# Will this change to a Trainium2 kernel pass its check?

The kernel runs 3 model parts in a row (vitl, musicgen, llama1b) on the 8 cores of one Trainium2 chip. It is written with Tile and Bass and kept as a source tree under src/, which a build step joins into one file. The check builds it, runs it in the instruction-level simulator with the race detector on, and compares the outputs with a reference. The source before the change passes.

## The change

~~~diff
--- a/src/schedule.py
+++ b/src/schedule.py
@@ -90,7 +90,7 @@
     consts.fill(k, 4, 2, v.wo[:, 0:512])
     vitl_attn.divide(k, v, 1)
     own[0].sums()
-    k.stream.some(3, "load_w1", behind=[first.recv[1]], depth=3)
+    k.stream.some(2, "load_w1", behind=[first.recv[1]], depth=3)
     vitl_attn.turn(k, v, 1)
     own[0].scales()
     fold.biases(k, "vitl_fold_out", [vitl_mlp.products(v)], 3)
@@ -127,7 +127,7 @@
     mg_prepare.scale(k, m, "wk", "g_a", range(4))
     consts.fill(k, 3, 3, v.wo[:, 0:512])
     out[0].sums()
-    k.stream.some(4, "load_w2", behind=[first.recv[1]], depth=3)
+    k.stream.some(2, "load_w2", behind=[first.recv[1]], depth=3)
     consts.fill(k, 2, 3, v.wo[:, 0:512])
     out[0].scales()
     consts.fill(k, 2, 3, v.wo[:, 0:512])
@@ -167,7 +167,7 @@
     mg_prepare.scale(k, m, "cq", "g_c")
     merging.some(3, 0)
     own[0].sums()
-    k.stream.some(5, "load_w3", behind=[first.recv[1]], depth=3)
+    k.stream.some(2, "load_w3", behind=[first.recv[1]], depth=3)
     consts.fill(k, 2, 3)
     own[0].scales()
     consts.fill(k, 2, 3)
@@ -196,21 +196,21 @@
     cross[0].open()
     cross[0].sums()
     fold.products(k, "mg_fold_m", mg_prepare.products(m, "mlp"), 3)
-    k.stream.some(4, "load_w4", behind=[first.recv[1]], depth=3)
+    k.stream.some(2, "load_w4", behind=[first.recv[1]], depth=3)
     cross[0].scales()
     fold.biases(k, "mg_fold_m_out", mg_prepare.products(m, "mlp"), 3)
     cross[0].normalize()
     cross[0].leave()
     x.normed(first)
+    mg_prepare.scale(k, m, "up", "g_m", range(5))
     mg_attn.divide(k, m, 1)
     mg_attn.turn(k, m, 1)
     mg_attn.weigh(k, m, 1)
     mg_attn.project(k, m, 1)
     x.scatter_half(second)
-    mg_prepare.scale(k, m, "up", "g_m")
+    mg_prepare.scale(k, m, "up", "g_m", range(5, 8))
     cross[0].low()
     consts.preload(k, F.Gelu_apprx_tanh)
-    merging.some(3, 0)
     mg_mlp.up(k, m, 0)
     k.stream.some(9, "load_c5", behind=[first.hT])
     seen()
@@ -228,9 +228,9 @@
     result.sums()
     llama_rows.leave(k, l)
     x.gather(4, l.odd, l.xT)
+    merging.some(len(merging.units), 0)
     mg_cross.query(k, m, 1)
     mg_cross.peaks(k, m, 1)
-    merging.some(len(merging.units), 0)
     mg_cross.divide(k, m, 1)
     mg_cross.turn(k, m, 1)
     mg_cross.weigh(k, m, 1)
~~~

## Review

The diff changes counts passed to k.stream.some, splits mg_prepare.scale for "up" so that tiles 0 to 4 come earlier, drops one merging.some(3, 0) and moves the last merging.some up in src/schedule.py. This look reads lines 40 to 118 of that file, through the first hunk: what are first and merging, and what does the surrounding order look like?

~~~text
$ cat -n src/schedule.py | sed -n '40,118p'
40	        stages(k, v, m, l, outs)
41	    k.x.close()
42	def stages(k, v, m, l, outs):
43	    merging = llama_merge.Merging(k, l)
44	    enter(k, v, m, l)
45	    out = vitl(k, v, m, l, merging)
46	    musicgen(k, v, m, l, merging, out)
47	    llama1b(k, v, m, l, merging, outs)
48	def enter(k, v, m, l):
49	    x, (first, second) = k.x, k.half
50	    vitl_enter.load(k, v)
51	    k.first.load(k.nc.scalar)
52	    v.cols.load(k.nc.scalar)
53	    vitl_enter.load_biases(k, v)
54	    consts.build(k)
55	    mine, theirs, last = v.loads(), m.loads(), l.loads()
56	    k.stream.plan([*mine, *theirs[:9]])
57	    for both in (last[0:2], last[2:4]):
58	        k.stream.by_turns(both)
59	    k.stream.plan([*theirs[9:], *last[4:]])
60	    k.stream.some(3, "load_first")
61	    k.gains.load(k.nc.sync)
62	    consts.preload(k, F.Exp)
63	    vitl_enter.scales(k, v)
64	    k.first.spread(7)
65	    for w in k.half:
66	        vitl_enter.leave(k, v, w.h)
67	        x.normed(w)
68	    llama_merge.diagonals(k, l)
69	    consts.rest(k)
70	    v.cols.spread(6)
71	    consts.fill(k, 7, 1, v.wk[:, 0:4, :])
72	    vitl_enter.heads(k, v, 0)
73	    k.stream.some(12, "load_entry", behind=[second.hT])
74	    vitl_enter.heads(k, v, 1)
75	def vitl(k, v, m, l, merging):
76	    x, (first, second) = k.x, k.half
77	    own = [vitl_own.attention(k, v, h) for h in (0, 1)]
78	    out = [vitl_own.result(k, v, h) for h in (0, 1)]
79	    vitl_attn.peaks(k, v, 0)
80	    consts.fill(k, 8, 4, v.wk[:, 0:4, :])
81	    vitl_attn.divide(k, v, 0)
82	    vitl_attn.turn(k, v, 0)
83	    vitl_attn.weigh(k, v, 0)
84	    vitl_attn.project(k, v, 0)
85	    x.scatter_half(first)
86	    vitl_attn.peaks(k, v, 1)
87	    own[0].open()
88	    k.gains.spread(3)
89	    fold.products(k, "vitl_fold", [vitl_mlp.products(v)], 3)
90	    consts.fill(k, 4, 2, v.wo[:, 0:512])
91	    vitl_attn.divide(k, v, 1)
92	    own[0].sums()
93	    k.stream.some(3, "load_w1", behind=[first.recv[1]], depth=3)
94	    vitl_attn.turn(k, v, 1)
95	    own[0].scales()
96	    fold.biases(k, "vitl_fold_out", [vitl_mlp.products(v)], 3)
97	    vitl_mlp.prepare(k, v)
98	    vitl_attn.weigh(k, v, 1)
99	    own[0].normalize()
100	    own[0].leave()
101	    x.normed(first)
102	    vitl_attn.project(k, v, 1)
103	    x.scatter_half(second)
104	    own[0].low()
105	    mg_prepare.source_flip(k, m)
106	    vitl_mlp.scale(k, v)
107	    consts.preload(k, F.Sigmoid)
108	    fold.products(k, "mg_fold", mg_prepare.products(m, "attn"), 3)
109	    fold.biases(k, "mg_fold_out", mg_prepare.products(m, "attn"), 3)
110	    mg_prepare.source(k, m)
111	    own[1].open()
112	    consts.fill(k, 8, 2, v.wo[:, 0:512])
113	    vitl_mlp.up(k, v, 0)
114	    k.stream.some(7, "load_c2", behind=[first.hT])
115	    own[1].sums()
116	    vitl_mlp.down(k, v, 0, (0,))
117	    mg_prepare.scale(k, m, "wq", "g_a", range(4))
118	    vitl_mlp.down(k, v, 0, (1,))
~~~

The stages are printed at src/schedule.py lines 42 to 47 and the stream.plan order at lines 55 to 59; first and second are halves of k.half; merging is llama_merge.Merging. The bodies of k.stream.some are not shown. This look, through the second and third hunks to the start of the fourth, asks in which order the later some calls and the merging calls stand.

~~~text
$ cat -n src/schedule.py | sed -n '118,197p'
118	    vitl_mlp.down(k, v, 0, (1,))
119	    x.scatter_half(first)
120	    own[1].scales()
121	    own[1].normalize()
122	    own[1].leave()
123	    x.normed(second)
124	    mg_prepare.scale(k, m, "wq", "g_a", range(4, 8))
125	    own[1].low()
126	    out[0].open()
127	    mg_prepare.scale(k, m, "wk", "g_a", range(4))
128	    consts.fill(k, 3, 3, v.wo[:, 0:512])
129	    out[0].sums()
130	    k.stream.some(4, "load_w2", behind=[first.recv[1]], depth=3)
131	    consts.fill(k, 2, 3, v.wo[:, 0:512])
132	    out[0].scales()
133	    consts.fill(k, 2, 3, v.wo[:, 0:512])
134	    out[0].normalize()
135	    out[0].leave()
136	    x.normed(first)
137	    mg_prepare.scale(k, m, "wk", "g_a", range(4, 8))
138	    vitl_mlp.up(k, v, 1)
139	    fold.products(k, "mg_fold_c", mg_prepare.products(m, "cross"), 3)
140	    mg_prepare.scale(k, m, "wv", "g_a")
141	    fold.biases(k, "mg_fold_c_out", mg_prepare.products(m, "cross"), 3)
142	    consts.preload(k, F.Exp)
143	    consts.fill(k, 3, 3, v.wo[:, 0:512])
144	    return out[1]
145	def musicgen(k, v, m, l, merging, out):
146	    x, (first, second) = k.x, k.half
147	    own = [mg_own.attention(k, h, v.y[h]) for h in (0, 1)]
148	    cross = [mg_own.cross(k, h) for h in (0, 1)]
149	    result = mg_own.result(k, 0)
150	    mg_attn.heads(k, m, 0)
151	    k.stream.some(7, "load_c3", behind=[first.hT])
152	    k.pool_after(first.hT)
153	    seen = x.gather_rows(6, v.y[0], first.rows, 24, hold=True)
154	    mg_attn.peaks(k, m, 0)
155	    vitl_mlp.down_pe(k, v, 1, (0,))
156	    mg_attn.divide(k, m, 0)
157	    mg_attn.turn(k, m, 0)
158	    vitl_mlp.down_out(k, v, 1, (0,))
159	    mg_attn.weigh(k, m, 0)
160	    mg_attn.project(k, m, 0)
161	    vitl_mlp.down_pe(k, v, 1, (1,))
162	    x.scatter_half(first)
163	    vitl_mlp.down_out(k, v, 1, (1,))
164	    x.scatter_half(second)
165	    out.open()
166	    own[0].open()
167	    mg_prepare.scale(k, m, "cq", "g_c")
168	    merging.some(3, 0)
169	    own[0].sums()
170	    k.stream.some(5, "load_w3", behind=[first.recv[1]], depth=3)
171	    consts.fill(k, 2, 3)
172	    own[0].scales()
173	    consts.fill(k, 2, 3)
174	    own[0].normalize()
175	    own[0].leave()
176	    x.normed(first)
177	    out.sums()
178	    own[0].low()
179	    merging.some(3, 0)
180	    out.scales()
181	    merging.some(2, 0)
182	    out.normalize()
183	    out.leave()
184	    x.normed(second)
185	    mg_cross.query(k, m, 0)
186	    k.stream.some(7, "load_c4", behind=[first.hT])
187	    mg_cross.peaks(k, m, 0)
188	    merging.some(2, 1)
189	    mg_cross.divide(k, m, 0)
190	    mg_cross.turn(k, m, 0)
191	    mg_cross.weigh(k, m, 0)
192	    mg_cross.project(k, m, 0)
193	    mg_attn.heads(k, m, 1)
194	    x.scatter_half(first)
195	    mg_attn.peaks(k, m, 1)
196	    cross[0].open()
197	    cross[0].sums()
~~~

From the name k.stream.some in the diff: which file defines the methods some, plan and by_turns, and which lines call them over the whole of src?

~~~text
$ grep -rnE 'def some|def by_turns|def plan|stream\.|class Stream|class Merging|def loads' src
src/vitl/plan.py:25:    def loads(self):
src/musicgen/plan.py:21:    def loads(self):
src/schedule.py:56:    k.stream.plan([*mine, *theirs[:9]])
src/schedule.py:58:        k.stream.by_turns(both)
src/schedule.py:59:    k.stream.plan([*theirs[9:], *last[4:]])
src/schedule.py:60:    k.stream.some(3, "load_first")
src/schedule.py:73:    k.stream.some(12, "load_entry", behind=[second.hT])
src/schedule.py:93:    k.stream.some(3, "load_w1", behind=[first.recv[1]], depth=3)
src/schedule.py:114:    k.stream.some(7, "load_c2", behind=[first.hT])
src/schedule.py:130:    k.stream.some(4, "load_w2", behind=[first.recv[1]], depth=3)
src/schedule.py:151:    k.stream.some(7, "load_c3", behind=[first.hT])
src/schedule.py:170:    k.stream.some(5, "load_w3", behind=[first.recv[1]], depth=3)
src/schedule.py:186:    k.stream.some(7, "load_c4", behind=[first.hT])
src/schedule.py:199:    k.stream.some(4, "load_w4", behind=[first.recv[1]], depth=3)
src/schedule.py:215:    k.stream.some(9, "load_c5", behind=[first.hT])
src/schedule.py:244:    k.stream.some(len(k.stream.parts), "load_last", behind=[l.xT], depth=4)
src/common/stream.py:4:class Stream:
src/common/stream.py:8:    def plan(self, loads):
src/common/stream.py:10:    def by_turns(self, loads):
src/common/stream.py:13:    def some(self, n, name, behind=(), depth=DEPTH):
src/common/vectors.py:11:    def loads(self):
src/llama1b/merge.py:22:class Merging:
src/llama1b/merge.py:26:    def some(self, n, half):
src/llama1b/plan.py:33:    def loads(self):
~~~

The grep shows the Stream class in src/common/stream.py and each call of some. The four counts in the diff become 2, which loads 1, 2, 3 and 2 fewer parts, so 8 fewer before load_last. This look asks how some takes parts from the plan.

~~~text
$ cat -n src/common/stream.py | sed -n '1,60p'
1	RING = 12
2	RUN = 1024
3	DEPTH = 8
4	class Stream:
5	    def __init__(self, core):
6	        self.core, self.next, self.parts = core, 0, []
7	        self.ring = [core.tc.alloc_semaphore(f"load{i}") for i in range(RING)]
8	    def plan(self, loads):
9	        self.parts += [(tensor, *part) for tensor, source in loads for part in in_runs(tensor, source)]
10	    def by_turns(self, loads):
11	        parts = [[(tensor, *part) for part in in_runs(tensor, source)] for tensor, source in loads]
12	        self.parts += [part for turn in zip(*parts) for part in turn]
13	    def some(self, n, name, behind=(), depth=DEPTH):
14	        nc, core = self.core.nc, self.core
15	        if behind:
16	            with core.section(f"{name}_behind") as s:
17	                nc.sync.keepalive_nop([nc.sync.lower_ap(t[:]) for t in behind])
18	                s.sp(nc.sync.nop())
19	                s.until(s.sp, *behind)
20	        now, self.parts = self.parts[:n], self.parts[n:]
21	        done, under_way, raised = {}, [], {}
22	        with core.tc.tile_critical(name=name, done=done):
23	            for tensor, dst, src in now:
24	                sem = self.ring[self.next % RING]
25	                self.next += 1
26	                if len(under_way) == depth:
27	                    nc.sync.wait_ge(*under_way.pop(0))
28	                nc.sync.dma_start(out=dst, in_=src).then_inc(sem, 16)
29	                raised[sem] = raised.get(sem, 0) + 16
30	                under_way.append((sem, raised[sem]))
31	                done[(sem, raised[sem])] = [t[:] for t in core.tensors_of(tensor)]
32	def behind_own(w):
33	    return w.rearrange("(q p e) c -> p q (e c)", q=4, e=2)
34	def in_runs(tensor, src):
35	    dst = tensor[:]
36	    if len(dst.shape) == 3 and dst.shape[1] == 2 * src.shape[1]:
37	        dst = dst.rearrange("p (q e) c -> p q (e c)", e=2)
38	    if len(dst.shape) == 2:
39	        return [(dst, src)]
40	    rows, cols = dst.shape[1:]
41	    step = max(1, 1024 // cols)
42	    part = lambda x, j, at: x[:, j : min(j + step, rows), at : min(at + RUN, cols)]
43	    return [(part(dst, j, at), part(src, j, at)) for j in range(0, rows, step) for at in range(0, cols, RUN)]
~~~

some pops the first n parts in plan order, and in_runs makes a 2-D tensor one part and cuts a 3-D one into blocks of at most 1024 columns, so fewer per call shifts later tensors to later calls. The ring index carries over while raised begins again at zero. This look, from the grep's line src/vitl/plan.py:25, asks which tensors stand first in the plan and with what shapes.

~~~text
$ cat -n src/vitl/plan.py | sed -n '1,60p'
1	from src.common.norm import Moments
2	from src.common.ops import BF16, F32
3	from src.common.stream import behind_own
4	from src.common.vectors import Columns
5	class Plan:
6	    def __init__(self, k):
7	        a, ins = k.arena, k.ins
8	        i = self.ins = {n.removeprefix("vitl_"): ins[n] for n in ins if n.startswith("vitl_")}
9	        self.wq, self.wk, self.wv = (a.place(f"vitl_{n}", f"vitl_{n}", [128, 8, 128], BF16) for n in ("wq", "wk", "wv"))
10	        self.wo = a.place("vitl_wo", "vitl_wo", [128, 1024], BF16)
11	        self.up = a.place("vitl_up", "vitl_up", [128, 8, 512], BF16)
12	        self.down = a.place("vitl_down", "vitl_down", [128, 4, 1024], BF16)
13	        entry = lambda name, shape, dtype=BF16: a.place("vitl_entry", name, shape, dtype)
14	        self.y = [a.place("vitl_y", f"vitl_y{h}", [128, 256], BF16) for h in (0, 1)]
15	        self.xown = [entry(f"xown{h}", [96, 256]) for h in (0, 1)]
16	        self.scaled = [entry(f"xscaled{h}", [128, 192], F32) for h in (0, 1)]
17	        self.b_o, self.b_down = (a.place("const", f"vitl_{n}", [4, 256], BF16) for n in ("b_o", "b_down"))
18	        self.gate = [a.place("flipT", f"vitl_gate{m}", [128, 192], F32, at=768 * m) for m in range(4)]
19	        self.moments = Moments(k, "const", "mx", 2)
20	        self.first = [("g_a", i["g_a"][:]), ("b_a", i["b_a"][:])]
21	        self.gains = [("vitl_g_m", i["g_m"][:]), ("vitl_b_m", i["b_m"][:])]
22	        self.cols = Columns(k, "vitl", [(n, i[b][:].unsqueeze(0)) for n, b in (("bq", "b_q"), ("bk", "b_k"), ("bv", "b_v"), ("bup", "b_up"))])
23	        self.bup = a.place("const", "vitl_up_bias", [128, 4], F32)
24	        self.bgate = a.place("const", "vitl_gate_bias", [128, 4], F32)
25	    def loads(self):
26	        i = self.ins
27	        t = lambda n: behind_own(i[n][:, :])
28	        return [(self.wk, t("w_k")), (self.wq, t("w_q")), (self.wv, t("w_v")), (self.wo, i["w_o"][:, :]), (self.up, t("w_up")),
29	                (self.down, i["w_down"][:, :].rearrange("(m p) e -> p m e", p=128))]
~~~

By in_runs, wk, wq, wv and wo are 1 part each, and up and down 4 each, so 12 parts; load_first and load_entry take 15 together, ending 3 parts into the loads of musicgen. From the grep's line src/musicgen/plan.py:21, this look asks which musicgen tensors follow, in what order and shapes, and in which arena regions.

~~~text
$ cat -n src/musicgen/plan.py | sed -n '1,60p'
1	from src.common.ops import BF16, F32
2	from src.common.stream import behind_own
3	class Plan:
4	    def __init__(self, k):
5	        a, ins = k.arena, k.ins
6	        self.ins = {n.removeprefix("musicgen_"): ins[n] for n in ins if n.startswith("musicgen_")}
7	        self.wq, self.wk, self.wv, self.cq = (a.place(f"mg_{n}", f"mg_{n}", [128, 8, 128], BF16) for n in ("wq", "wk", "wv", "cq"))
8	        self.ck, self.cv = (a.place(f"mg_{n}", f"mg_{n}", [128, 6, 128], BF16) for n in ("ck", "cv"))
9	        self.wo, self.co = (a.place(f"mg_{n}", f"mg_{n}", [128, 1024], BF16) for n in ("wo", "co"))
10	        self.up = a.place("mg_up", "mg_up", [128, 8, 512], BF16)
11	        self.down = a.place("mg_down", "mg_down", [128, 4, 1024], BF16)
12	        self.mem = a.place("vitl_entry", "mem", [128, 768], BF16)
13	        self.memT = a.place("vitl_entry", "memT", [128, 6, 128], BF16)
14	        self.kT = a.place("heads", "mem_kT", [128, 128], BF16)
15	        self.v = a.place("heads", "mem_v", [128, 128], BF16)
16	        self.bias = a.place("const", "mg_bias", [128, 3], F32)
17	        self.cbias = a.place("const", "mg_cbias", [128, 1], F32)
18	        self.ubias = a.place("const", "mg_ubias", [128, 4], F32)
19	        self.zero = a.place("const", "mg_zero", [128, 1], F32)
20	        self.gains = [(n, self.ins[n][:]) for n in ("g_a", "b_a", "g_c", "b_c", "g_m", "b_m")]
21	    def loads(self):
22	        i = self.ins
23	        t = lambda n: behind_own(i[n][:, :])
24	        source = lambda n: i[n][:, :].rearrange("(p j) e -> p j e", j=6)
25	        return [(self.mem, i["mem"][:, :]), (self.ck, source("w_ck")), (self.cv, source("w_cv")),
26	                (self.wq, t("w_q")), (self.wk, t("w_k")), (self.wv, t("w_v")), (self.wo, i["w_o"][:, :]), (self.cq, t("w_cq")), (self.co, i["w_co"][:, :]),
27	                (self.up, t("w_up")), (self.down, i["w_down"][:, :].rearrange("(m p) e -> p m e", p=128))]
~~~

In musicgen/plan.py mem through co are 1 part each, so after load_entry come wq, wk, wv: load_w1 used to bring all three, and with 2 it brings wq and wk, wv moving to load_c2 at src/schedule.py line 114. From fold.products and "up" in the diff: which lines of src read wv, up and the products of "attn" and "mlp"?

~~~text
$ grep -rnE 'def products|def biases|def scale\(|m\.(wq|wk|wv|cq|up)\b|"attn"|"mlp"|"cross"|getattr' src
src/vitl/mlp.py:6:def products(p):
src/vitl/mlp.py:12:def scale(k, p, tiles=range(8)):
src/musicgen/prepare.py:25:def products(p, name):
src/musicgen/prepare.py:26:    return {"attn": [([p.wq, p.wk, p.wv], "b_a", p.bias, None)], "cross": [([p.cq], "b_c", p.cbias, None)], "mlp": [([p.up], "b_m", p.ubias, None)]}[name]
src/musicgen/prepare.py:27:def scale(k, p, name, gain, tiles=range(8)):
src/musicgen/prepare.py:28:    fold.scale(k, f"mg_scale_{name}", [getattr(p, name)], gain, tiles)
src/schedule.py:108:    fold.products(k, "mg_fold", mg_prepare.products(m, "attn"), 3)
src/schedule.py:109:    fold.biases(k, "mg_fold_out", mg_prepare.products(m, "attn"), 3)
src/schedule.py:139:    fold.products(k, "mg_fold_c", mg_prepare.products(m, "cross"), 3)
src/schedule.py:141:    fold.biases(k, "mg_fold_c_out", mg_prepare.products(m, "cross"), 3)
src/schedule.py:198:    fold.products(k, "mg_fold_m", mg_prepare.products(m, "mlp"), 3)
src/schedule.py:201:    fold.biases(k, "mg_fold_m_out", mg_prepare.products(m, "mlp"), 3)
src/common/mix.py:63:def products(k, s, w, t, pairs):
src/common/fold.py:2:def products(k, name, parts, bank):
src/common/fold.py:13:def biases(k, name, parts, bank):
src/common/fold.py:26:def scale(k, name, weights, gain, tiles=range(8)):
src/build.py:6:module's names by string (globals(), getattr on a module), assignments to another module's names.
src/build.py:52:            if ours and (n not in self.tree.body or getattr(n, "level", 0)):
src/build.py:85:        at = f"{path_of(self.name)}:{getattr(n, 'lineno', 0)}"
src/build.py:116:            outer = [*a.defaults, *filter(None, a.kw_defaults), *getattr(n, "decorator_list", ())]
src/build.py:117:            outer += [x for x in (*(y.annotation for y in args), getattr(n, "returns", None)) if x]
src/llama1b/rows.py:31:def scale(k, p):
~~~

src/musicgen/prepare.py line 26 lists wv in the "attn" products, and schedule.py line 108 issues them before load_c2 on line 114; up is in "mlp", line 198. Hazards: wv read before its load, ring counts reused, later tensors late. This look asks whether fold.products really reads the weights, on which engine.

~~~text
$ cat -n src/common/fold.py | sed -n '1,45p'
1	from src.common.ops import A, group
2	def products(k, name, parts, bank):
3	    bank = k.banks[bank]
4	    with k.section(name) as s:
5	        col = 0
6	        for weights, bias, out, more in parts:
7	            for w in weights:
8	                for m in range(w.shape[2] // 128):
9	                    group(k, s, bank[:, col : col + 1], [(w[:, j, 128 * m : 128 * m + 128], k.gains.bf16(bias)[:, j : j + 1]) for j in range(8)])
10	                    col += 1
11	            s.until(s.pe, *weights)
12	        s.until(s.pe, bank, k.gains.raw)
13	def biases(k, name, parts, bank):
14	    nc, bank, col = k.nc, k.banks[bank], 0
15	    with k.section(name) as s:
16	        for weights, bias, out, more in parts:
17	            src = bank[:, col : col + out.shape[1]]
18	            col += out.shape[1]
19	            if more is None:
20	                s.dve(nc.vector.tensor_copy(out=out[:], in_=src))
21	            else:
22	                s.dve(nc.vector.tensor_tensor(out=out[:], in0=src, in1=more, op=A.add))
23	                s.until(s.dve, *k.tensors_of(more))
24	            s.ends(s.dve, out)
25	        s.until(s.dve, bank)
26	def scale(k, name, weights, gain, tiles=range(8)):
27	    with k.section(name) as s:
28	        for w in weights:
29	            for j in tiles:
30	                s.dve(k.nc.vector.tensor_scalar(out=w[:, j, :], in0=w[:, j, :], scalar1=k.gains[gain][:, j : j + 1], scalar2=None, op0=A.mult))
31	            s.ends(s.dve, w)
32	        s.until(s.dve, k.gains.wide)
~~~

fold.py line 9 has group read every chunk of each weight as a matmul operand, so wv is read, with the read counted on s.pe, while its load is still ahead in program order; scale at line 30 writes the weights on vector. From a.place and k.section: where are they and the mg_wv region defined?

~~~text
$ grep -rnE 'def place|def section|def tensors_of|class Arena|class Section|mg_wv|mg_wk|def until|def ends|tile_critical|alloc_sbuf|def lower_ap' src
src/common/owner.py:9:    def section(self, step):
src/common/arena.py:8:    "mg_wq": 2 * KB, "mg_wk": 2 * KB, "mg_wv": 2 * KB, "mg_wo": 2 * KB,
src/common/arena.py:39:class Arena:
src/common/arena.py:42:    def place(self, region, name, shape, dtype, at=None):
src/common/arena.py:51:        return self.nc.alloc_sbuf_tensor_at(name, list(shape), dtype, offset=BASE + lo + at)
src/common/core.py:13:class Section:
src/common/core.py:20:        self.guard = self.core.tc.tile_critical(name=self.name, done=self.done)
src/common/core.py:23:    def ends(self, count, *tensors):
src/common/core.py:25:    def until(self, count, *tensors):
src/common/core.py:40:    def section(self, name):
src/common/core.py:50:    def tensors_of(self, *views, but=()):
src/common/stream.py:22:        with core.tc.tile_critical(name=name, done=done):
src/build.py:181:    def place(name):
~~~

Arena.place puts each tensor at a fixed byte with alloc_sbuf_tensor_at, and src/common/arena.py line 8 gives mg_wq, mg_wk, mg_wv and mg_wo 2 KB each. This look asks whether another tensor can lie in the mg_wv bytes.

~~~text
$ cat -n src/common/arena.py | sed -n '1,55p'
1	from src.common.ops import BF16, F32
2	SIZE = {BF16: 2, F32: 4}
3	BASE, END = 16512, 229344
4	KB = 1024
5	WEIGHTS = {
6	    "vitl_wq": 2 * KB, "vitl_wk": 2 * KB, "vitl_wv": 2 * KB, "vitl_wo": 2 * KB,
7	    "vitl_up": 8 * KB, "vitl_down": 8 * KB,
8	    "mg_wq": 2 * KB, "mg_wk": 2 * KB, "mg_wv": 2 * KB, "mg_wo": 2 * KB,
9	    "mg_cq": 2 * KB, "mg_ck": 1536, "mg_cv": 1536, "mg_co": 2 * KB,
10	    "mg_up": 8 * KB, "mg_down": 8 * KB,
11	    "llama_gate": 32 * KB, "llama_up": 32 * KB, "llama_down": 32 * KB,
12	}
13	WORK = {
14	    "all": 2 * 4 * KB,
15	    "hT": 2 * 3 * KB,
16	    "send": 4 * 2 * KB,
17	    "recv": 4 * 2 * KB,
18	    "probs": 4 * 1536,
19	    "flipT": 4 * 1536,
20	    "heads": 3840,
21	    "own": 2 * 2 * KB,
22	    "const": 7 * KB,
23	}
24	def _ends(start, sizes):
25	    out = {}
26	    for name, size in sizes.items():
27	        out[name] = (start, start + size)
28	        start += size
29	    return out, start
30	PLAN, _w = _ends(0, WEIGHTS)
31	_work, _top = _ends(_w, WORK)
32	PLAN |= _work
33	PLAN["vitl_entry"] = PLAN["llama_down"]
34	PLAN["vitl_y"] = PLAN["mg_ck"]
35	PLAN["vitl_rows"] = (PLAN["vitl_wq"][0], PLAN["vitl_wo"][1])
36	PLAN["mg_rows"] = (PLAN["mg_wq"][0], PLAN["mg_wo"][1])
37	PLAN["llama_hid"] = (PLAN["vitl_up"][0], PLAN["vitl_down"][1])
38	assert BASE + _top <= END, BASE + _top - END
39	class Arena:
40	    def __init__(self, nc):
41	        self.nc, self.used = nc, {}
42	    def place(self, region, name, shape, dtype, at=None):
43	        lo, hi = PLAN[region]
44	        size = SIZE[dtype]
45	        for n in shape[1:]:
46	            size *= n
47	        if at is None:
48	            at = self.used.get(region, 0)
49	            self.used[region] = at + (size + 31) // 32 * 32
50	        assert lo + at + size <= hi, (region, name, at, size, hi - lo)
51	        return self.nc.alloc_sbuf_tensor_at(name, list(shape), dtype, offset=BASE + lo + at)
~~~

In arena.py mg_wv has bytes of its own except for mg_rows at line 36, which spans mg_wq to mg_wo; who places there is not yet read. At schedule.py line 108 no load of wv has run in the new order. This look, from the grep's src/common/core.py lines 13 to 50, asks whether a section makes a read wait for a load issued later in program order.

~~~text
$ cat -n src/common/core.py | sed -n '1,75p'
1	from concourse import mybir
2	from src.common.arena import Arena
3	from src.common.banks import Banks
4	ENGINES = ("pe", "act", "dve", "pool", "sp")
5	SETS = 4
6	class Count:
7	    def __init__(self, sem):
8	        self.sem, self.n = sem, 0
9	    def __call__(self, ins, by=1):
10	        ins.then_inc(self.sem, by)
11	        self.n += by
12	        return self.n
13	class Section:
14	    def __init__(self, core, name):
15	        self.core, self.name, self.done, self.last = core, name, {}, []
16	        turn = core.turn % SETS
17	        core.turn += 1
18	        self.counts = self.pe, self.act, self.dve, self.pool, self.sp = [Count(s) for s in core.sets[turn]]
19	    def __enter__(self):
20	        self.guard = self.core.tc.tile_critical(name=self.name, done=self.done)
21	        self.guard.__enter__()
22	        return self
23	    def ends(self, count, *tensors):
24	        self.done.setdefault((count.sem, count.n), []).extend(t[:] for t in tensors)
25	    def until(self, count, *tensors):
26	        self.last.append((count, tensors))
27	    def rest(self, *tensors):
28	        self.last += [(count, tensors) for count in self.counts]
29	    def __exit__(self, *exc):
30	        for count, tensors in [*self.last, *((count, ()) for count in self.counts)]:
31	            if count.n:
32	                self.done.setdefault((count.sem, count.n), []).extend(t[:] for t in tensors)
33	        return self.guard.__exit__(*exc)
34	class Core:
35	    def __init__(self, tc, ins, outs):
36	        self.tc, self.nc, self.ins, self.outs = tc, tc.nc, ins, outs
37	        self.arena, self.banks = Arena(tc.nc), Banks(tc.nc)
38	        self.sets = [[tc.alloc_semaphore(f"s{i}_{e}") for e in ENGINES] for i in range(SETS)]
39	        self.turn = 0
40	    def section(self, name):
41	        return Section(self, name)
42	    def half_banks(self, h):
43	        return [self.banks.of(h, 1, i) for i in (0, 1)]
44	    def pool_after(self, tensor):
45	        g = self.nc.gpsimd
46	        with self.section("pool_after") as s:
47	            g.keepalive_nop([g.lower_ap(tensor[:])])
48	            s.pool(g.nop())
49	            s.until(s.pool, tensor)
50	    def tensors_of(self, *views, but=()):
51	        found = {v.tensor.name: v.tensor for v in (x[:] for x in views)}
52	        for t in but:
53	            found.pop(t[:].tensor.name, None)
54	        return list(found.values())
~~~

In core.py a section is a tile_critical with a done table that maps a semaphore and a count of the section's own instructions to the tensors named by ends and until; lines 13 to 49 show no wait on a load issued later, so wv at line 108 is open. The other user of mg_rows was not read. This look, in lib/concourse, asks whether the libraries check a read of unwritten SBUF, and where.

~~~text
$ grep -rnE '[Uu]ninit|[Uu]nwritten|never written|not been written|before (it is|being) written|read.before.write|require_finite|nan_fill|poison' lib/concourse
(library or docs, not printed)
~~~

The grep in lib/concourse shows a field check_uninitialized_reads with the default True at timeline_sim.py line 176, and names with poison pages and require_finite; how the simulator uses each was not read. Still open: mg_up before line 198, the users of mg_rows, the ring counts, and the merging order. Does the changed kernel stop on wv?

## Verdict

1. The change cuts four stream.some counts from 3, 4, 5 and 4 to 2, moves tiles 0 to 4 of the mg_prepare.scale of up ahead, drops a merging.some(3, 0) and moves the last merging.some up. stream.py line 20 pops parts in plan order, so parts slide toward later calls.
2. By in_runs and vitl/plan.py lines 25-29, the vitl parts are 1+1+1+1+4+4 = 12. load_first and load_entry take 3+12 = 15, which ends after mem, ck and cv (musicgen/plan.py lines 25-26, 1 part each).
3. Before, load_w1 took 3 parts, wq, wk and wv, at schedule.py line 93, ahead of fold.products on line 108. Now it takes wq and wk; wv waits for load_c2 at line 114.
4. prepare.py line 26 puts wv among the "attn" products, and fold.py line 9 feeds its eight chunks to group, counted on s.pe. So wv is read before its load is issued. The load behind it likely waits for that reader, so this is likely no race and no cycle.
5. arena.py line 8 gives mg_wv 2 KB; mg_rows at line 36 shares them, and its users were not read. The bytes are unwritten or another tensor's, a bad read either way. A stop as NaN is the lesser possibility.
6. Open: mg_up, read at line 198, stands later in the plan and may be late too; ring counts across calls and the merging order were not settled. The wv read stands earlier and weighs most.

Forecast: bad read.

## The check

~~~text
tile_stack_vitl_musicgen_llama1b.py: 37 modules, 1470 lines
E   concourse.bass_interp.WorkerFailure: Worker process crashed during simulation: 1 (exit code 1), 2 (exit code 1), 3 (exit code 1), 4 (exit code 1), 5 (exit code 1), 6 (exit code 1), 7 (exit code 1), 8 (exit code 1)
E   Worker 1 raised RuntimeError: Attempt to read data for sbuf tensor timed_kernel/mg_wv_186 (id: 98) accessed memory that's uninitialized [len(self.mem_ids) = 170]
E   caused by RuntimeError: in instruction I-996: OpDebugInfo(OpDebugInfoData { op_name: None, tensorizer_id: None, filename: Some("tile_stack_vitl_musicgen_llama1b.py"), lineno: Some(24), bass_funcname: Some("common_ops__group"), kernel_name: Some("test_tile_stack_vitl_musicgen_llama1b:timed_kernel"), 
E   (The other workers' errors are in this exception's `raised`, and on stderr.)
1 failed
~~~

## Finding the cause

The run answers yes: worker 1, core 0, raises on uninitialized mg_wv at instruction I-996 in group. mg_up before schedule.py line 198 is still open. This look, from the grep's line src/llama1b/plan.py:33, asks how many parts last[0:2] and last[2:4] put ahead of mg_up.

~~~text
$ cat -n src/llama1b/plan.py | sed -n '1,60p'
1	from src.common.ops import BF16, F32
2	from src.common.stream import behind_own
3	from src.llama1b.config import ROWS
4	class Plan:
5	    def __init__(self, k):
6	        a, ins = k.arena, k.ins
7	        self.ins = {n.removeprefix("llama1b_"): ins[n] for n in ins if n.startswith("llama1b_")}
8	        pieces = lambda n, shape: [a.place(f"llama_{n}", f"llama_{n}{i}", shape, BF16, at=8192 * i) for i in range(4)]
9	        self.gate, self.up = pieces("gate", [128, 4, 1024]), pieces("up", [128, 4, 1024])
10	        self.down = pieces("down", [128, 2, 2048])
11	        hid = lambda name, shape, dtype=BF16: a.place("llama_hid", f"l_{name}", shape, dtype)
12	        many = lambda n, name, *spec: [hid(f"{name}{i}", *spec) for i in range(n)]
13	        self.hidT = many(4, "hidT", [128, 2, ROWS])
14	        self.g, self.u, self.act = (many(2, name, [128, 2, ROWS], F32) for name in ("g", "u", "act"))
15	        self.y = hid("y", [128, 512])
16	        self.odd = hid("odd", [128, ROWS])
17	        self.square, self.root = hid("square", [128, 8, ROWS]), hid("root", [ROWS, 2], F32)
18	        self.parts, self.scale = hid("parts", [ROWS, 2, ROWS]), hid("scale", [128, ROWS], F32)
19	        self.xg = many(2, "xg", [128, 4, ROWS])
20	        self.diag = a.place("all", "l_diag", [128, 2, 8, 128], BF16, at=0)
21	        self.xT = a.place("hT", "l_xT", [128, 8, 8, 12], BF16, at=0)
22	        w = k.half[0]
23	        self.send, self.recv = w.send, w.recv
24	        self.all = a.place("all", "l_all", [ROWS, 2048], BF16)
25	        g = self.ins["g_m"]
26	        self.gains = [("g0", g[0:1024]), ("g1", g[1024:2048])]
27	    def wide(self, name):
28	        w = self.ins[name]
29	        for half in (0, 1):
30	            rows = behind_own(w[1024 * half : 1024 * half + 1024, :])
31	            for q in (0, 2):
32	                yield rows[:, q : q + 2, :]
33	    def loads(self):
34	        rows = self.ins["w_down"][:, :].rearrange("(m p) e -> p m e", p=128)
35	        gate, up = (list(zip(t, self.wide(n))) for t, n in ((self.gate, "w_gate"), (self.up, "w_up")))
36	        return [w[i] for t in (0, 1) for w in (gate, up) for i in (t, t + 2)] + [(t, rows[:, 2 * i : 2 * i + 2, :]) for i, t in enumerate(self.down)]
~~~

llama1b/plan.py gives each gate, up and down piece 4 parts, so the two turns are 16 parts before mg_up; with load_w1 at 3 the calls through load_c4 bring 4+2+7+2+7 = 22 parts past co, so mg_up, parts 17 to 20 past co, would be whole by load_c4. The merging order is still open. This look, from the grep's src/llama1b/merge.py line 22, asks which pieces each unit reads and writes.

~~~text
$ cat -n src/llama1b/merge.py | sed -n '1,70p'
1	from src.common.ops import F, LEFT, RIGHT
2	def diagonals(k, p):
3	    with k.section("llama_diag") as s:
4	        for a in (0, 1):
5	            for j in range(8):
6	                s.act(k.nc.scalar.activation(out=p.diag[:, a, j, :], in_=k.consts.ident[:], func=F.Copy, scale=k.first[f"g{a}"][:, j : j + 1]))
7	        s.until(s.act, p.diag, k.consts.ident, k.first.wide)
8	def merge(k, p, units, banks):
9	    nc = k.nc
10	    with k.section("llama_merge") as s:
11	        for i, (w, j, side) in enumerate(units):
12	            cols, upper, lower = (LEFT, RIGHT)[side], w[j // 4], w[2 + j // 4]
13	            bank = banks[i % len(banks)]
14	            if i >= len(banks):
15	                nc.tensor.wait_ge(s.act.sem, i + 1 - len(banks))
16	            for a, rows in enumerate((upper, lower)):
17	                ins = nc.tensor.matmul(bank[:], lhsT=p.diag[:, a, j, :], rhs=rows[:, j % 4, cols], start=a == 0, stop=a == 1)
18	            nc.scalar.wait_ge(s.pe.sem, s.pe(ins))
19	            s.act(nc.scalar.activation(out=upper[:, j % 4, cols], in_=bank[:], func=F.Copy))
20	        s.until(s.pe, p.diag, *k.tensors_of(*(w[2 + j // 4] for w, j, _ in units)))
21	        s.until(s.act, *k.tensors_of(*(w[j // 4] for w, j, _ in units)), *banks[: len(units)])
22	class Merging:
23	    def __init__(self, k, p):
24	        self.k, self.p = k, p
25	        self.units = [(w, j, side) for w in (p.gate, p.up) for j in range(4) for side in (0, 1)]
26	    def some(self, n, half):
27	        now, self.units = self.units[:n], self.units[n:]
28	        merge(self.k, self.p, now, self.k.half_banks(half))
~~~

merge.py lines 20 to 25 show 16 units that read gate and up pieces 0 and 2, since w[j // 4] with j below 4 is piece 0 and the lower piece 2; the first eight units need parts 1 to 8, likely in by load_c3. This look, at the end of src/schedule.py, asks what reads gate, up or mg_up after load_w4.

~~~text
$ cat -n src/schedule.py | sed -n '193,265p'
193	    mg_attn.heads(k, m, 1)
194	    x.scatter_half(first)
195	    mg_attn.peaks(k, m, 1)
196	    cross[0].open()
197	    cross[0].sums()
198	    fold.products(k, "mg_fold_m", mg_prepare.products(m, "mlp"), 3)
199	    k.stream.some(2, "load_w4", behind=[first.recv[1]], depth=3)
200	    cross[0].scales()
201	    fold.biases(k, "mg_fold_m_out", mg_prepare.products(m, "mlp"), 3)
202	    cross[0].normalize()
203	    cross[0].leave()
204	    x.normed(first)
205	    mg_prepare.scale(k, m, "up", "g_m", range(5))
206	    mg_attn.divide(k, m, 1)
207	    mg_attn.turn(k, m, 1)
208	    mg_attn.weigh(k, m, 1)
209	    mg_attn.project(k, m, 1)
210	    x.scatter_half(second)
211	    mg_prepare.scale(k, m, "up", "g_m", range(5, 8))
212	    cross[0].low()
213	    consts.preload(k, F.Gelu_apprx_tanh)
214	    mg_mlp.up(k, m, 0)
215	    k.stream.some(9, "load_c5", behind=[first.hT])
216	    seen()
217	    mg_mlp.down(k, m, 0)
218	    x.scatter_half(first)
219	    own[1].open()
220	    own[1].sums()
221	    own[1].scales()
222	    own[1].normalize()
223	    own[1].leave()
224	    x.normed(second)
225	    own[1].low()
226	    result.open()
227	    consts.preload(k, F.Exp)
228	    result.sums()
229	    llama_rows.leave(k, l)
230	    x.gather(4, l.odd, l.xT)
231	    merging.some(len(merging.units), 0)
232	    mg_cross.query(k, m, 1)
233	    mg_cross.peaks(k, m, 1)
234	    mg_cross.divide(k, m, 1)
235	    mg_cross.turn(k, m, 1)
236	    mg_cross.weigh(k, m, 1)
237	    llama_rows.gain(k, l)
238	    mg_cross.project(k, m, 1)
239	    x.scatter_half(second)
240	def llama1b(k, v, m, l, merging, outs):
241	    x, (first, second) = k.x, k.half
242	    cross, result = mg_own.cross(k, 1), mg_own.result(k, 1)
243	    llama_gate.gate(k, l, 0)
244	    k.stream.some(len(k.stream.parts), "load_last", behind=[l.xT], depth=4)
245	    store_half(k, outs[0], 0, first.rows)
246	    llama_rows.root(k, l)
247	    consts.preload(k, F.Silu)
248	    cross.open()
249	    llama_gate.gate(k, l, 1)
250	    llama_rows.scale(k, l)
251	    llama_gate.gate(k, l, 2)
252	    llama_gate.hidden(k, l, 0)
253	    cross.sums()
254	    llama_gate.gate(k, l, 3)
255	    llama_gate.hidden(k, l, 1)
256	    cross.scales()
257	    llama_gate.hidden(k, l, 2)
258	    llama_gate.hidden(k, l, 3)
259	    cross.normalize()
260	    cross.leave()
261	    x.normed(second)
262	    consts.preload(k, F.Gelu_apprx_tanh)
263	    cross.low()
264	    k.pool_after(l.hidT[3])
265	    x.gather_rows(6, first.top, first.rows1, 24)
~~~

llama_gate.gate(k, l, 0) stands at schedule.py line 243, ahead of load_last at line 244. With load_w1 at 3, parts after load_w1 up to load_c5 are 4+3+2+7+2+7+2+9 = 36 counting wo, cq and co, so up1 and up3 would be late there. Which pieces does gate read?

~~~text
$ grep -rnE 'p\.(gate|up|xT|xg|y)\b|^def |range\(' src/llama1b
src/llama1b/down.py:3:def down(k, p, groups, columns=(0, 1, 2, 3)):
src/llama1b/down.py:29:def own(k, p):
src/llama1b/down.py:34:        for q in range(4):
src/llama1b/down.py:37:        s.act(nc.scalar.activation(out=p.y[:], in_=bank[:], func=F.Copy))
src/llama1b/down.py:39:        s.until(s.act, p.y, bank)
src/llama1b/rows.py:4:def leave(k, p):
src/llama1b/rows.py:7:def by_core(ap):
src/llama1b/rows.py:8:    return ap.rearrange("p (r u) -> p r u", r=8)
src/llama1b/rows.py:9:def gain(k, p):
src/llama1b/rows.py:13:            s.dve(k.nc.vector.tensor_tensor(out=p.xg[a][:].rearrange("p j (r u) -> p j r u", r=8), in0=p.xT[:, :, 4:8, :].rearrange("p r j u -> p j r u"),
src/llama1b/rows.py:15:            s.ends(s.dve, p.xg[a])
src/llama1b/rows.py:16:        s.until(s.dve, p.xT, k.first.wide)
src/llama1b/rows.py:17:def root(k, p):
src/llama1b/rows.py:20:        nc.tensor.wait_ge(s.act.sem, s.act(nc.scalar.activation(out=p.square[:].rearrange("p j (r u) -> p r j u", r=8), in_=p.xT[:], func=F.Square)))
src/llama1b/rows.py:21:        for j in range(8):
src/llama1b/rows.py:27:        s.until(s.act, p.xT)
src/llama1b/rows.py:31:def scale(k, p):
src/llama1b/merge.py:2:def diagonals(k, p):
src/llama1b/merge.py:5:            for j in range(8):
src/llama1b/merge.py:8:def merge(k, p, units, banks):
src/llama1b/merge.py:25:        self.units = [(w, j, side) for w in (p.gate, p.up) for j in range(4) for side in (0, 1)]
src/llama1b/gate.py:4:def gate(k, p, g):
src/llama1b/gate.py:7:        for i, (w, m) in enumerate((w, m) for w in (p.gate, p.up) for m in (2 * g, 2 * g + 1)):
src/llama1b/gate.py:9:            merged = [(w[0][:, j, cols], p.xT[:, :, j, :]) for j in range(4)]
src/llama1b/gate.py:10:            apart = [(w[1 + 2 * a][:, j, cols], by_core(p.xg[a][:, j, :])) for a in (0, 1) for j in range(4)]
src/llama1b/gate.py:12:        s.until(s.pe, p.xT, *p.xg, *(w[i] for w in (p.gate, p.up) for i in (0, 1, 3)), bank)
src/llama1b/gate.py:13:def hidden(k, p, g):
src/llama1b/gate.py:17:    view = lambda i: bank[:, 2 * ROWS * i : 2 * ROWS * i + 2 * ROWS].rearrange("p (m t) -> p m t", m=2)
src/llama1b/plan.py:8:        pieces = lambda n, shape: [a.place(f"llama_{n}", f"llama_{n}{i}", shape, BF16, at=8192 * i) for i in range(4)]
src/llama1b/plan.py:12:        many = lambda n, name, *spec: [hid(f"{name}{i}", *spec) for i in range(n)]
src/llama1b/plan.py:34:        rows = self.ins["w_down"][:, :].rearrange("(m p) e -> p m e", p=128)
~~~

gate.py line 12 names pieces 0, 1 and 3 of gate and up as read at schedule.py line 243, before load_last, so up1 and up3 must be loaded by load_c5. Not read: how Tile treats a ring semaphore used again, and who places in mg_rows. Does the kernel pass with wv back in load_w1 and the other parts in the next c load?

The message names mg_wv as uninitialized at I-996, inside group. fold.products (src/schedule.py line 108) passes wq, wk and wv to group, fold.py line 9. The parts run wk to down of vitl (12), mem, ck, cv, wq, wk, wv. load_first and load_entry take 15, and load_w1 with count 2 stops at wk, so wv would come in load_c2, line 114, after its reader. The diff line that lowers load_w1 from 3 to 2 sets it off. The other lowered counts lose 2+3+2 = 7 more parts before load_last: llama_gate.gate at line 243 reads up1 and up3, and they would be short by those 7. The patch restores load_w1 and gives 2, 3 and 2 to load_c3, load_c4 and load_c5.

~~~diff
--- a/src/schedule.py
+++ b/src/schedule.py
@@ -90,7 +90,7 @@
     consts.fill(k, 4, 2, v.wo[:, 0:512])
     vitl_attn.divide(k, v, 1)
     own[0].sums()
-    k.stream.some(2, "load_w1", behind=[first.recv[1]], depth=3)
+    k.stream.some(3, "load_w1", behind=[first.recv[1]], depth=3)
     vitl_attn.turn(k, v, 1)
     own[0].scales()
     fold.biases(k, "vitl_fold_out", [vitl_mlp.products(v)], 3)
@@ -148,7 +148,7 @@
     cross = [mg_own.cross(k, h) for h in (0, 1)]
     result = mg_own.result(k, 0)
     mg_attn.heads(k, m, 0)
-    k.stream.some(7, "load_c3", behind=[first.hT])
+    k.stream.some(9, "load_c3", behind=[first.hT])
     k.pool_after(first.hT)
     seen = x.gather_rows(6, v.y[0], first.rows, 24, hold=True)
     mg_attn.peaks(k, m, 0)
@@ -183,7 +183,7 @@
     out.leave()
     x.normed(second)
     mg_cross.query(k, m, 0)
-    k.stream.some(7, "load_c4", behind=[first.hT])
+    k.stream.some(10, "load_c4", behind=[first.hT])
     mg_cross.peaks(k, m, 0)
     merging.some(2, 1)
     mg_cross.divide(k, m, 0)
@@ -212,7 +212,7 @@
     cross[0].low()
     consts.preload(k, F.Gelu_apprx_tanh)
     mg_mlp.up(k, m, 0)
-    k.stream.some(9, "load_c5", behind=[first.hT])
+    k.stream.some(11, "load_c5", behind=[first.hT])
     seen()
     mg_mlp.down(k, m, 0)
     x.scatter_half(first)
~~~

The kernel likely passes: wv is loaded before line 108, and load_c3, load_c4 and load_c5 end after 15, 27 and 40 parts past co, as in the source before the change. If it fails, the moved merging call or the moved scale of up is the likely place.

~~~text
tile_stack_vitl_musicgen_llama1b.py: 37 modules, 1470 lines
Relative error of output 0 in the simulator: 3.860e-03
Relative error of output 1 in the simulator: 5.912e-03
Relative error of output 2 in the simulator: 6.884e-03
1 passed
~~~

The fix was run again with one part left out at a time (lines of the changed kernel):
- src/schedule.py:93: needed; without it: E   concourse.bass_interp.WorkerFailure: Worker process crashed during simulation: 1 (exit code 1), 2 (exit code 1), 3 (exit code 1), 4 (exit code 1), 5 (exit code 1), 6 (exit code 1), 7 (exit code 1)
- src/schedule.py:151: needed; without it: E   concourse.bass_interp.WorkerFailure: Worker process crashed during simulation: 1 (exit code 1), 2 (exit code 1), 3 (exit code 1), 4 (exit code 1), 5 (exit code 1), 6 (exit code 1), 7 (exit code 1)
- src/schedule.py:186: needed; without it: E   concourse.bass_interp.WorkerFailure: Worker process crashed during simulation: 1 (exit code 1), 2 (exit code 1), 3 (exit code 1), 4 (exit code 1), 5 (exit code 1), 6 (exit code 1), 7 (exit code 1)
- src/schedule.py:215: needed; without it: E   concourse.bass_interp.WorkerFailure: Worker process crashed during simulation: 1 (exit code 1), 2 (exit code 1), 3 (exit code 1), 4 (exit code 1), 5 (exit code 1), 6 (exit code 1), 7 (exit code 1)

## Why

Stream.some in src/common/stream.py takes the next n parts of the plan, so with load_w1 cut from 3 to 2 in src/schedule.py, mg_wv slid from line 93 to load_c2 at line 114. fold.products at line 108 passes mg_wv to group before that, and worker 1 stopped in group on uninitialized mg_wv. The other three cuts take 7 more parts from before llama_gate.gate at line 243, which reads up1 and up3. Restoring load_w1 and adding 2, 3 and 2 parts to load_c3, load_c4 and load_c5 passed; leaving out any one of the four crashed, but those lines name no tile, so the later readers are not isolated.

By the printed counts, the kernel held where the calls of some had reached all of mg_wv before line 108 and of up1 and up3 before line 243, and failed where they fell short.

Read before the verdict: src/schedule.py:40-118, src/schedule.py:118-197, src/common/stream.py:1-60, src/vitl/plan.py:1-60, src/musicgen/plan.py:1-60, src/common/fold.py:1-45, src/common/arena.py:1-55, src/common/core.py:1-75.
